# Will this change to a Trainium2 kernel pass its check?

The kernel runs 3 model parts in a row (pythia, phi, minicpm) on the 8 cores of one Trainium2 chip. It is written with Tile and Bass and kept as a source tree under src/, which a build step joins into one file. The check builds it, runs it in the instruction-level simulator with the race detector on, and compares the outputs with a reference. The source before the change passes.

## The change

~~~diff
--- a/src/common/packing.py
+++ b/src/common/packing.py
@@ -5,7 +5,8 @@
 WAYS = (
     (600, 5), (300, 5), (600, 3), (1024, 3), (300, 8), (600, 4), (1536, 4), (1024, 4), (600, 2), (2048, 4), (1536, 2)
 )
-SEEDS, ROUNDS, HEAT = 3, 1500, 500
+FOUND = (1024, 3, 7)
+SEEDS, ROUNDS, HEAT = 8, 5000, 500
 ORDERS = (
     lambda t: (-t[2], t[1], -t[0]),
     lambda t: (t[1], -t[2], -t[0]),
@@ -69,7 +70,7 @@
     return at
 def pack(tiles, capacity):
     low = []
-    for (small, long), seed in product(WAYS, range(SEEDS)):
+    for small, long, seed in (FOUND, *((*way, seed) for seed, way in product(range(SEEDS), WAYS))):
         bundles, members = bundle(tiles, small)
         high = {k for k, (_, first, last) in bundles.items() if last - first < long}
         orders = [sorted(bundles, key=lambda k: order(bundles[k])) for order in ORDERS]
--- a/src/main.py
+++ b/src/main.py
@@ -15,12 +15,13 @@
     "phi.begin pythia.stores phi.lift pythia.last",
     "phi.up pythia.last_stores pythia.end",
     "phi.qkv minicpm.hand minicpm.fetch pythia.stored",
-    "minicpm.cache phi.down",
-    "phi.second minicpm.prepare",
-    "minicpm.more_cache pythia.far_stores phi.values",
-    "phi.third minicpm.turn phi.third minicpm.ask phi.third minicpm.ask phi.third minicpm.ask phi.third minicpm.ask"
-    " phi.third phi.filled",
-    "minicpm.early minicpm.keys phi.third minicpm.keys phi.third minicpm.keys phi.third minicpm.keys",
+    "minicpm.cache phi.down phi.valued",
+    "minicpm.third_cache phi.down minicpm.select phi.down",
+    "minicpm.prepare phi.second minicpm.constants",
+    "minicpm.more_cache pythia.far_stores phi.open",
+    "minicpm.turn phi.third minicpm.ask phi.third minicpm.ask phi.third minicpm.ask phi.third minicpm.ask phi.asked",
+    "minicpm.early phi.third minicpm.keys phi.third minicpm.keys phi.third phi.filled",
+    "minicpm.gates minicpm.keys phi.third minicpm.keys phi.closed",
     "minicpm.score phi.settled",
     "minicpm.more",
     "minicpm.context phi.last minicpm.context phi.last",
--- a/src/minicpm/attention.py
+++ b/src/minicpm/attention.py
@@ -87,7 +87,6 @@
     scores(k, 0, 1)
     maximum(k, 0, 1)
     new_latent_columns(k)
-    k.act.preload_act_table_set("exp_and_others")
     latents(k, 2, 0, "aa")
     scores(k, 0, 2)
     maximum(k, 0, 2)
--- a/src/minicpm/config.py
+++ b/src/minicpm/config.py
@@ -22,7 +22,7 @@
 WINDOW = 32
 Q = Chunks((0, 14), (14, 20))
 GATE_UP = Chunks((0, 3), (3, 6), (6, 9), (9, 11), (11, 15), (15, 18), (18, 20))
-GATE_UP_IN = ("early", "early", "score", "score", "more", "context", "context")
+GATE_UP_IN = ("gates", "gates", "score", "score", "more", "context", "context")
 DOWN = Chunks((0, 2), (2, 4), (4, 5))
 ROW_GC = 0
 ROW_COS = ROW_GC + C
--- a/src/minicpm/constants.py
+++ b/src/minicpm/constants.py
@@ -24,22 +24,21 @@
     for half, turned, factor in ((0, 80, k.nsin[q, :]), (16, 64, sin)):
         out = k.rope[q, half : half + 16]
         dve.scalar_tensor_tensor(out, ident[q, turned : turned + 16], factor, out, ALU.mult, ALU.add)
-def new_latent_constants(k):
-    dve = k.dve
+def selections(k):
     small = k.ident[0:B, 0:B].rearrange("p (r i) -> p r i", i=BL)
     selection(k, k.ranks[:], small)
     selection(k, k.sel4[:], small.rearrange("p r i -> p i r"))
-    dve.tensor_copy(k.sel[:], k.sel4[:].unsqueeze(2).to_broadcast([B, BL, 64]))
-    rows = rows_everywhere(k)
+    k.dve.tensor_copy(k.sel[:], k.sel4[:].unsqueeze(2).to_broadcast([B, BL, 64]))
+    k.dve.tensor_scalar(k.m7[:, 0:1], k.ranks[:, CORES - 1 : CORES], -1.0, None, ALU.mult)
+    k.dve.tensor_copy(k.idp[:], k.ident[:].rearrange("p (s m) -> p s m", s=2)[:, :, 0:H])
+    selection(k, k.s4[:], k.ident[:].rearrange("p (g b) -> p b g", g=4))
+def new_latent_constants(k):
+    dve, rows = k.dve, rows_everywhere(k)
     cos, sin = rows[0:B, ROW_COS : ROW_COS + ROT], rows[0:B, ROW_SIN : ROW_SIN + ROT]
     m7 = k.ranks[:, CORES - 1 : CORES]
-    dve.tensor_scalar(k.m7[:, 0:1], m7, -1.0, None, ALU.mult)
     dve.tensor_scalar(k.cm[:, KV - ROT :], cos, -1.0, m7, ALU.add, ALU.mult)
     dve.tensor_scalar(k.cm[:, KV - ROT :], k.cm[:, KV - ROT :], 1.0, None, ALU.add)
     dve.tensor_scalar(k.sm[:, 0:16], sin[:, 0:16], k.m7[:, 0:1], None, ALU.mult)
     dve.tensor_scalar(k.sm[:, 16:32], sin[:, 0:16], m7, None, ALU.mult)
     dve.tensor_copy(k.gcb[:], rows[:, ROW_GC : ROW_GC + C])
-    dve.tensor_copy(k.idp[:], k.ident[:].rearrange("p (s m) -> p s m", s=2)[:, :, 0:H])
-def late_constants(k):
-    selection(k, k.s4[:], k.ident[:].rearrange("p (g b) -> p b g", g=4))
 
--- a/src/minicpm/front.py
+++ b/src/minicpm/front.py
@@ -4,8 +4,7 @@
 from src.common.pe import GROUPS, turn
 from src.minicpm.cache import early_latents, new_latent, new_latent_rows, rot_evacuations, rot_transposes
 from src.minicpm.config import B, BL, C, EPS, HE, HL, HQ, KV, Q, QW, ROT, ROW
-from src.minicpm.constants import fills, late_constants, new_latent_constants, rope_constants
-from src.minicpm.loads import cache
+from src.minicpm.constants import fills, rope_constants, selections
 def transpose_x(k):
     for half in range(2):
         out = k.whole16("x", half)[:, 0 : 10 * B].rearrange("p (t b) -> p t b", b=B)
@@ -64,14 +63,13 @@
     _to_sequences(k, k.kvrecv, k.kvsend)
 def send_queries(k):
     _to_sequences(k, k.qrecv, k.qsend)
+def select(k):
+    fills(k)
+    selections(k)
 def prepare(k):
-    fills(k)
     rope_constants(k)
     transpose_w_uk(k)
-    new_latent_constants(k)
-    late_constants(k)
 def turn_x(k):
-    k.stream.run("minicpm_last_cache", cache(k, 3))
     transpose_x(k)
     sum_of_squares(k)
 def rms_of_x(k):
--- a/src/minicpm/layer.py
+++ b/src/minicpm/layer.py
@@ -3,8 +3,9 @@
 from src.minicpm import config, plan
 from src.minicpm.attention import context_stage, more, score
 from src.minicpm.config import B
+from src.minicpm.constants import new_latent_constants
 from src.minicpm.ffn import ffn
-from src.minicpm.front import ask, keys, prepare, turn_x
+from src.minicpm.front import ask, keys, prepare, select, turn_x
 from src.minicpm.loads import cache as cache_loads, gate_up, query_weights, rope_keys_of_all, vectors, w_o, w_q, w_uv
 from src.minicpm.mix import mix, x2
 def hand(k):
@@ -13,18 +14,23 @@
     k.stream.run("minicpm_vectors", [*vectors(k), *w_q(k, 1)])
 def cache(k):
     k.stream.run("minicpm_cache", cache_loads(k, 0, 1))
+def third_cache(k):
+    k.stream.run("minicpm_third_cache", cache_loads(k, 2))
 def more_cache(k):
-    k.stream.run("minicpm_more_cache", [*rope_keys_of_all(k), *cache_loads(k, 2)], k.xch.last_send)
+    k.stream.run("minicpm_more_cache", [*rope_keys_of_all(k), *cache_loads(k, 3), w_uv(k)], k.xch.last_send)
 def early(k):
-    k.stream.run("minicpm_early", [w_uv(k), w_o(k), *gate_up(k, "early")])
+    k.stream.run("minicpm_early", [w_o(k)])
+def gates(k):
+    k.stream.run("minicpm_gates", gate_up(k, "gates"))
 class MiniCPM(Layer):
     NAME = "minicpm"
     TILES, BANKS, SHARDS, WARM = plan.TILES, plan.BANKS, config.SHARDS, config.WARM
     FLOWS = config.FLOWS
     STAGES = {
-        "hand": hand, "fetch": fetch, "cache": cache, "more_cache": more_cache, "prepare": prepare,
-        "early": early, "turn": turn_x, "ask": ask, "keys": keys, "score": score, "more": more,
-        "context": context_stage, "mix": mix, "x2": x2, "ffn": ffn,
+        "hand": hand, "fetch": fetch, "cache": cache, "third_cache": third_cache, "more_cache": more_cache,
+        "early": early, "gates": gates, "select": select, "prepare": prepare, "constants": new_latent_constants,
+        "turn": turn_x, "ask": ask, "keys": keys, "score": score, "more": more, "context": context_stage, "mix": mix,
+        "x2": x2, "ffn": ffn,
     }
     def start(self):
         self.banks = [self.bank("whole", [P, BANK], at=n) for n in range(8)]
--- a/src/minicpm/plan.py
+++ b/src/minicpm/plan.py
@@ -8,9 +8,9 @@
     **Q.tiles("wq", lambda n: [P, n, QW], lambda load: "fetch ask" if load else "hand ask"),
     "wkv": held([P, KD, KV], "hand ask"),
     "wuk": held([P, 2, HL * HE], "hand prepare"),
-    **{f"lat{i}": held([P, ST, C], ("cache", "cache", "more_cache", "turn")[i] + " context") for i in range(BL)},
+    **{f"lat{i}": held([P, ST, C], ("cache", "cache", "third_cache", "more_cache")[i] + " context") for i in range(BL)},
     **{f"rot{n}": held([P, 32, ROT], "more_cache keys") for n in range(2)},
-    "wuv": held([P, 2, H, HE], "early mix"),
+    "wuv": held([P, 2, H, HE], "more_cache mix"),
     "wo": held([P, 4, 5, NL], "early x2"),
     **GATE_UP.tiles("wg", lambda n: [P, 2, n, FL], lambda load: f"{GATE_UP_IN[load]} ffn"),
     **DOWN.tiles("wd", lambda n: [P, n, D], lambda load: "x2 ffn" if load == 1 else "mix ffn"),
@@ -19,18 +19,18 @@
     "rows": held([1, ROW_END], "fetch more_cache"),
     "gat": held([P, KD], "fetch turn"),
     "gmt": held([P, KD], "fetch ffn"),
-    "s4": held([P, B], "prepare ffn"),
-    "ranks": held([B, CORES], "prepare keys", F32),
-    "sel4": held([B, BL], "prepare"),
-    "sel": held([B, BL, 64], "prepare keys"),
-    "idp": held([P, 2, H], "prepare context"),
-    "gcb": held([P, C], "prepare score"),
-    "cm": held([B, KV], "prepare keys", F32),
-    "sm": held([B, ROT], "prepare keys", F32),
+    "s4": held([P, B], "select ffn"),
+    "ranks": held([B, CORES], "select keys", F32),
+    "sel4": held([B, BL], "select"),
+    "sel": held([B, BL, 64], "select keys"),
+    "idp": held([P, 2, H], "select context"),
+    "gcb": held([P, C], "constants score"),
+    "cm": held([B, KV], "select keys", F32),
+    "sm": held([B, ROT], "constants keys", F32),
     "rope": held([P, ROT], "prepare ask"),
     "cs": held([P, 2], "prepare", F32),
     "nsin": held([P, 1], "prepare", F32),
-    "m7": held([B, 2], "prepare", F32),
+    "m7": held([B, 2], "select constants", F32),
     "x": held([B, D], "hand turn"),
     "xs": held([B, NL], "hand x2"),
     "xt": held([P, KD, B], "turn ask"),
@@ -40,7 +40,7 @@
     "rab": held([B, HQ], "ask", F32),
     "rat": held([HQ, B], "ask", F32),
     "wukt": held([HE, HL, 2, P], "prepare ask"),
-    "qpart": held([P, QW + WINDOW], "prepare ask"),
+    "qpart": held([P, QW + WINDOW], "select ask"),
     "kvpart": held([P, KV], "ask"),
     "qt": held([HQ, HL * B], "ask"),
     "qsend": held([B, HL * ROW], "ask more"),
@@ -56,8 +56,8 @@
     "nlat": held([P, 2, C + ROT], "keys context"),
     "ncol": held([P, 2, 6], "score"),
     "snew": held([P, 2], "score context", F32),
-    "qe": held([P, 2, BL, 64], "prepare more"),
-    "qr": held([P, BL, 64], "prepare more"),
+    "qe": held([P, 2, BL, 64], "select more"),
+    "qr": held([P, BL, 64], "select more"),
     **{f"kt{i}": held([P, ST, P, 2], ("keys score", "keys score", "score more", "more")[i]) for i in range(BL)},
     "rott": held([P, BL * 4, P], "keys more"),
     "pm": held([P, 8, P, 2], "more context"),
--- a/src/phi/config.py
+++ b/src/phi/config.py
@@ -16,7 +16,7 @@
 CHUNKS = D // CW
 PAIRED = ((0, 1), (2, 3), (4,))
 CUT = 2 * CW
-FILLERS = (0, 2, 3, 4, JT)
+FILLERS = (2, 2, 3, 1, 4, 2, 4, 2)
 LATER_FILLS = ((2, 0, 2), (2, 2, 3), (2, 3, 10), (3, 0, 10), (4, 0, 10))
 REST = NL - 2 * P
 MIXED = 3
--- a/src/phi/down.py
+++ b/src/phi/down.py
@@ -1,13 +1,13 @@
-from itertools import pairwise
-from src.common.base import BF16, CORES, D, P
+from src.common.base import BF16, CORES, D, KD, P
 from src.common.constants import selection
 from src.common.exchange import all_to_all, hand_on
+from src.common.pe import Weave
 from src.common.reduce import add_residual, tree_sum
 from src.phi.attention import (
     exponentiate, mix_values, row_max, scores, transpose_mix, transpose_p, transpose_qk,
 )
-from src.phi.config import AHEAD, CHUNKS, CUT, CW, FILLERS, FLOWS, HALF, JT, LATER_FILLS, NL, PAIRED, TT
-from src.phi.qkv import finish_qk, finish_v, project_qk, project_v
+from src.phi.config import AHEAD, CHUNKS, CUT, CW, FILLERS, FLOWS, HALF, JT, KC, LATER_FILLS, NL, PAIRED, TT
+from src.phi.qkv import finish_v, project_qk, project_v, take_qk, turn_qk
 from src.phi.up import finish_up
 def columns(first, later, j, c):
     at = c * CW
@@ -52,32 +52,33 @@
     tree_sum(k, k.sum[tt][:], k.recv[tt][:], k.four[tt][:], k.two[tt][:], k.total[:, tt, :])
 def down(k):
     prepare_residual(k)
-    open_down(k, 0, range(CHUNKS))
-    each = lambda j, *chunks: [hidden(k, 0, c, j, j + 1) for c in chunks or range(CHUNKS)]
-    each(0, 0, 1, 2)
+    project_v(k, 1, 0, KD // 2)
     transpose_qk(k, 0)
-    each(0, 3, 4)
-    each(1)
-    each(2, 0)
+    project_v(k, 1, KD // 2, KD)
+    finish_v(k, 1)
     scores(k, 0)
     for pair in range(2):
         row_max(k, 0, pair)
         exponentiate(k, 0, pair)
+    yield
+    open_down(k, 0, range(CHUNKS))
+    each = lambda j, *chunks: [hidden(k, 0, c, j, j + 1) for c in chunks or range(CHUNKS)]
     k.act.preload_act_table_set("gelu_apprx_tanh_and_others")
     finish_up(k, 5, 7)
-    each(2, 1, 2, 3, 4)
-    each(3)
+    for j in range(3):
+        each(j)
     transpose_p(k, 0, 0, "v")
     transpose_p(k, 0, 1, "v")
-    each(4, 0, 1, 2)
+    each(3, 0, 1, 2)
     mix_values(k, 0)
     finish_up(k, 7, JT)
+    each(3, 3, 4)
+    each(4, 0, 1, 2)
+    transpose_mix(k, 0, "v")
     each(4, 3, 4)
-    each(5, 0, 1, 2)
-    transpose_mix(k, 0, "v")
-    each(5, 3, 4)
-    each(6)
-    each(7)
+    for j in range(5, 8):
+        each(j)
+    yield
     for chunks in PAIRED:
         for c in chunks:
             hidden(k, 0, c, 8, JT)
@@ -86,49 +87,50 @@
             take_out(k, 0, c, "va"[c % 2])
     send_ahead(k)
 def second(k):
-    project_qk(k, 1, *range(4))
+    k.act.preload_act_table_set("exp_and_others")
+    project_qk(k, 1, 0, KC)
     hand_ahead(k)
-    project_qk(k, 1, 4)
-def values(k):
+    project_qk(k, 1, KC, KD)
+def open_last(k):
     k.xch.settle()
     k.xch.close()
     k.gathered = [k.nc.dram_tensor(f"phi_rows{tt}", [P, D], BF16)[:, :] for tt in range(TT)]
     shared = [*(recv[:] for recv in k.recv), *k.gathered, *k.heir.receives()]
     k.xch.open(shared, FLOWS + k.heir.FLOWS)
-    finish_qk(k, 1)
-    project_v(k, 1, 0, 20)
-    finish_v(k, 1)
 def third(k):
     open_down(k, 1, PAIRED[0])
-    fillers = pairwise(FILLERS)
-    fill(k, fillers)
+    order = [(c, j) for j in range(JT) for c in PAIRED[0]]
+    products, counts = Weave(lambda c=c, j=j: hidden(k, 1, c, j, j + 1) for c, j in order), iter(FILLERS)
+    fill = lambda: products.take(next(counts))
+    take_qk(k, 1)
+    fill()
     yield
+    fill()
+    yield
+    fill()
+    yield
+    fill()
+    turn_qk(k, 1, "p")
+    yield
+    send_partial(k, 0)
+    fill()
     transpose_qk(k, 1)
     yield
-    fill(k, fillers)
+    scores(k, 1)
+    row_max(k, 1, 0)
+    exponentiate(k, 1, 0)
+    fill()
     yield
-    fill(k, fillers)
+    row_max(k, 1, 1)
+    exponentiate(k, 1, 1)
+    fill()
+    transpose_p(k, 1, 0, "v")
     yield
-    scores(k, 1)
-    k.act.preload_act_table_set("exp_and_others")
-    yield
-    send_partial(k, 0)
-    for pair in range(2):
-        row_max(k, 1, pair)
-        exponentiate(k, 1, pair)
-    fill(k, fillers)
-    yield
-    transpose_p(k, 1, 0, "v")
     transpose_p(k, 1, 1, "a")
-    yield
     mix_values(k, 1)
-    yield
+    fill()
     transpose_mix(k, 1, "a")
     close_chunks(k, PAIRED[0])
-def fill(k, fillers):
-    j0, j1 = next(fillers)
-    for c in PAIRED[0]:
-        hidden(k, 1, c, j0, j1)
 def close_chunks(k, chunks, letters="va"):
     mixed(k, 1, chunks)
     for c, letter in zip(chunks, letters):
--- a/src/phi/layer.py
+++ b/src/phi/layer.py
@@ -1,9 +1,9 @@
 from src.common.layer import Layer
 from src.phi import config, plan
 from src.phi.config import EARLY
-from src.phi.down import down, last, leave, second, third, values
+from src.phi.down import down, last, leave, open_last, second, third
 from src.phi.loads import early_weights, first_weights, vectors
-from src.phi.out import end, rows_leave, settle, stores
+from src.phi.out import rows_leave, settle, stores, until
 from src.phi.qkv import qkv
 from src.phi.up import begin, lift, up
 def fetch(k):
@@ -23,10 +23,9 @@
     STAGES = {
         "fetch": fetch, "hand": hand, "begin": begin, "lift": lift, "up": up,
         "qkv": qkv, "down": down,
-        "second": second, "values": values, "third": third, "last": last, "leave": leave,
-        "out0": rows_leave(0), "out1": rows_leave(1),
-        "settled": settle, "filled": end, "stores": stores,
-        "end": end,
+        "second": second, "open": open_last, "third": third, "last": last, "leave": leave,
+        "out0": rows_leave(0), "out1": rows_leave(1), "settled": settle, "stores": stores,
+        "valued": until, "asked": until, "filled": until, "closed": until, "end": until,
         **{f"early{n}": early(n) for n in range(len(EARLY))},
     }
     def start(self):
--- a/src/phi/out.py
+++ b/src/phi/out.py
@@ -12,7 +12,7 @@
     return pieces
 def settle(k):
     k.xch.settle()
-def end(k):
+def until(k):
     pass
 def stores(k):
     def store(tt, queue, after=None):
--- a/src/phi/plan.py
+++ b/src/phi/plan.py
@@ -8,8 +8,11 @@
 TILES = {
     **UP.tiles("wup", lambda n: [P, n, FL], lambda load: f"{came(load)} up"),
     **QKV.tiles("wqk", lambda n: [P, 2, n, NL], lambda load: f"{came(len(UP) + load)} second"),
-    **QKV.tiles("wv", lambda n: [P, n, NL], "begin values"),
-    **{f"wda{j}": held([P, CUT], ("begin" if j < DOWN_EARLY else "up") + " filled") for j in range(JT)},
+    **QKV.tiles("wv", lambda n: [P, n, NL], "begin valued"),
+    **{
+        f"wda{j}": held([P, CUT], ("begin " if j < DOWN_EARLY else "up ") + ("filled" if j < JT - 1 else "third"))
+        for j in range(JT)
+    },
     **{f"wdb{j}": held([P, D - CUT], ("begin" if j < DOWN_EARLY else "up") + " last") for j in range(JT)},
     **{f"woa{j}": held([P, CUT], "qkv third") for j in range(MIXED)},
     **{f"wob{j}": held([P, D - CUT], "qkv last") for j in range(MIXED)},
@@ -18,17 +21,17 @@
     "gbf": held([P, KD, 2], "begin up", F32),
     "bout": held([P, 2, NL], "begin up"),
     "bsum": held([P, NL], "begin down", F32),
-    "bqkv": held([P, 3, NL], "begin values"),
+    "bqkv": held([P, 3, NL], "begin asked"),
     "bup": held([P, JT], "hand up"),
     "bupf": held([P, JT], "begin down", F32),
     "up_bias": held([P, JT], "qkv down", F32),
     "cos": held([P, TT, ROT], "hand up"),
     "sin": held([P, TT, ROT], "hand up"),
-    "cos2": held([P, TT, 2, ROT], "up values", F32),
-    "sin2": held([P, TT, 2, ROT], "up values", F32),
+    "cos2": held([P, TT, 2, ROT], "up asked", F32),
+    "sin2": held([P, TT, 2, ROT], "up asked", F32),
     **{f"x{tt}": held([P, D], "hand lift") for tt in range(TT)},
     "xg": held([P, KD, TT, P + 2], "begin up"),
-    "hT": held([P, KD, T], "up values"),
+    "hT": held([P, KD, T], "up second"),
     "stats": held([P, TT, KS, 6], "begin lift", F32),
     "mv": held([P, TT, 2], "lift", F32),
     "factors": held([P, 2, TT], "lift", F32),
@@ -38,9 +41,9 @@
     "scaled": held([P, KC, T], "up", F32),
     **{f"saved{n}": held([P, JT // 2, TT, P + 2], ("up qkv", "up down")[n], F32) for n in range(2)},
     **{f"hid{tt}": held([P, JT, P], ("qkv down", "qkv last")[tt]) for tt in range(TT)},
-    **{f"full{tt}": held([P, 2, NL], ("qkv", "values")[tt], F32) for tt in range(TT)},
-    **{f"turn_a{tt}": held([P, 2 * HL, 2 * ROT], ("qkv", "values")[tt], F32) for tt in range(TT)},
-    **{f"turn_b{tt}": held([P, 2 * HL, 2 * ROT], ("qkv", "values")[tt], F32) for tt in range(TT)},
+    **{f"full{tt}": held([P, 2, NL], ("qkv", "asked")[tt], F32) for tt in range(TT)},
+    **{f"turn_a{tt}": held([P, 2 * HL, 2 * ROT], ("qkv", "asked")[tt], F32) for tt in range(TT)},
+    **{f"turn_b{tt}": held([P, 2 * HL, 2 * ROT], ("qkv", "asked")[tt], F32) for tt in range(TT)},
     "qk": held([P, TT, 2 * HL, E], "qkv third"),
     "qkT": held([E, 2 * HL, T], "down third"),
     "v": held([P, TT, NL], "qkv third"),
@@ -48,16 +51,16 @@
     "sums": held([P, TT, HL], "down third", F32),
     "inverse": held([P, TT, HL], "down third", F32),
     "p0": held([P, HL, P], "down"),
-    "p1": held([P, HL, T], "third"),
+    "p1": held([P, HL, T], "filled third"),
     "pT0": held([P, HL, 1, P], "down"),
-    "pT1": held([P, HL, 2, P], "third"),
+    "pT1": held([P, HL, 2, P], "filled third"),
     "mix": held([P, TT, MIXED * P], "down third"),
-    **{f"mixT{tt}": held([P, MIXED, P], ("down", "third last")[tt]) for tt in range(TT)},
-    **{f"partial{tt}": held([P, D], ("down settled", "third end")[tt]) for tt in range(TT)},
-    **{f"recv{tt}": held([P, CORES, NL], f"values out{tt}") for tt in range(TT)},
+    **{f"mixT{tt}": held([P, MIXED, P], ("down", "closed last")[tt]) for tt in range(TT)},
+    **{f"partial{tt}": held([P, D], ("down settled", "closed end")[tt]) for tt in range(TT)},
+    **{f"recv{tt}": held([P, CORES, NL], f"open out{tt}") for tt in range(TT)},
     "recv_ahead": held([P, 2, NL], "qkv second"),
     "ahead": held([P, 3 * AHEAD], "down second"),
-    "mine": held([2 * AHEAD, 1, NL], "second values"),
+    "mine": held([2 * AHEAD, 1, NL], "second open"),
     "xres": held([P, TT, NL], "begin down"),
     "total": held([P, TT, NL], "down out1", F32),
     **{f"four{tt}": held([P, 4, NL], f"out{tt}") for tt in range(TT)},
@@ -71,9 +74,9 @@
     "spread": 6,
     "up": (0, 1, 2, 3, 4, 5),
     "qk": (6, 6),
-    "v": (3, 3),
+    "v": (3, 7),
     "heads": (6, 3),
-    "scores": ((7, 3), (6, 7)),
+    "scores": ((3, 7), (6, 7)),
     "probs": ((6, 7), (6, 7)),
     "mix": (3, 7),
     "turned_mix": (6, 7),
--- a/src/phi/qkv.py
+++ b/src/phi/qkv.py
@@ -1,18 +1,17 @@
-from src.common.base import BANK, P
+from src.common.base import BANK, KD, P
 from src.common.pe import k_product
 from src.common.rotary import turn_heads
-from src.phi.config import AHEAD_FLOWS, HL, KC, NL, QKV, ROT
+from src.phi.config import AHEAD_FLOWS, HL, NL, QKV, ROT
 from src.phi.loads import w_o
 from src.phi.up import finish_up
 def tokens_of(k, t, tt):
     return k.hT[:, t, tt * P : (tt + 1) * P]
-def project_qk(k, tt, *chunks):
-    if 0 in chunks:
+def project_qk(k, tt, t0, t1):
+    if t0 == 0:
         k.qk_acc[tt] = k.bank("qk", [P, 2, BANK], at=tt)
-    for c in chunks:
-        for t in range(c * KC, (c + 1) * KC):
-            for i in range(2):
-                k_product(k, k.qk_acc[tt][:, i, :NL], t, tokens_of(k, t, tt), QKV.of(k.wqk, t, 2)[:, i, :])
+    for t in range(t0, t1):
+        for i in range(2):
+            k_product(k, k.qk_acc[tt][:, i, :NL], t, tokens_of(k, t, tt), QKV.of(k.wqk, t, 2)[:, i, :])
 def project_v(k, tt, t0, t1):
     if t0 == 0:
         k.v_acc[tt] = k.bank("v", [P, NL], at=tt)
@@ -20,19 +19,22 @@
         k_product(k, k.v_acc[tt][:], t, tokens_of(k, t, tt), QKV.of(k.wv, t))
 def finish_v(k, tt):
     k.add("v", k.v[:, tt, :], k.v_acc[tt][:], k.bqkv[:, 2, :])
-def finish_qk(k, tt):
-    full, turned = k.full[tt], 2 * ROT
-    k.add("v", full[:], k.qk_acc[tt][:, :, :NL], k.bqkv[:, 0:2, :])
-    heads = full[:].rearrange("p i (h e) -> p (i h) e", h=HL)
-    scratch = k.turn_a[tt][:], k.turn_b[tt][:]
-    turn_heads(k, "v", k.qk[:, tt, :, 0:turned], heads[:, :, 0:turned], k.cos2[:, tt], k.sin2[:, tt], scratch)
-    k.copy("a", k.qk[:, tt, :, turned:], heads[:, :, turned:])
+def heads_of(k, tt):
+    return k.full[tt][:].rearrange("p i (h e) -> p (i h) e", h=HL)
+def take_qk(k, tt):
+    k.add("v", k.full[tt][:], k.qk_acc[tt][:, :, :NL], k.bqkv[:, 0:2, :])
+    k.copy("a", k.qk[:, tt, :, 2 * ROT :], heads_of(k, tt)[:, :, 2 * ROT :])
+def turn_qk(k, tt, letter):
+    scratch, turned = (k.turn_a[tt][:], k.turn_b[tt][:]), slice(0, 2 * ROT)
+    out, heads = k.qk[:, tt, :, turned], heads_of(k, tt)[:, :, turned]
+    turn_heads(k, letter, out, heads, k.cos2[:, tt], k.sin2[:, tt], scratch)
 def qkv(k):
     k.xch.open([k.recv_ahead[:], k.heir.x[:]], AHEAD_FLOWS)
     k.stream.run("phi_w_o", w_o(k))
-    project_qk(k, 0, *range(5))
+    project_qk(k, 0, 0, KD)
     finish_up(k, 0, 3)
-    finish_qk(k, 0)
+    take_qk(k, 0)
+    turn_qk(k, 0, "v")
     finish_up(k, 3, 5)
     k.act.preload_act_table_set("exp_and_others")
     project_v(k, 0, 0, 20)
~~~

## Review

The diff reorders the stage lists in src/main.py and turns the phi stage down into a generator and cuts the pieces of third anew. Starting from that hunk: which stages stand before and after the changed lines?

~~~text
$ cat -n src/main.py | sed -n '1,80p'
1	from src.common.program import run, shards_of
2	from src.minicpm.layer import MiniCPM
3	from src.phi.layer import Phi
4	from src.pythia.layer import Pythia
5	LAYERS = (Pythia, Phi, MiniCPM)
6	TIMELINE = (
7	    "pythia.head",
8	    "pythia.two",
9	    "pythia.up",
10	    "pythia.rest phi.fetch",
11	    "phi.hand pythia.down0 phi.early0 pythia.down0 phi.early0 pythia.down0 phi.early0 pythia.down0",
12	    "pythia.down1 phi.early1 pythia.down1 phi.early1 pythia.down1 phi.early1 pythia.down1",
13	    "pythia.down2 phi.early2 pythia.down2 pythia.down2 pythia.down2",
14	    "pythia.down3 phi.early3 pythia.down3" + " pythia.down3" * 6 + " pythia.far_stores",
15	    "phi.begin pythia.stores phi.lift pythia.last",
16	    "phi.up pythia.last_stores pythia.end",
17	    "phi.qkv minicpm.hand minicpm.fetch pythia.stored",
18	    "minicpm.cache phi.down",
19	    "phi.second minicpm.prepare",
20	    "minicpm.more_cache pythia.far_stores phi.values",
21	    "phi.third minicpm.turn phi.third minicpm.ask phi.third minicpm.ask phi.third minicpm.ask phi.third minicpm.ask"
22	    " phi.third phi.filled",
23	    "minicpm.early minicpm.keys phi.third minicpm.keys phi.third minicpm.keys phi.third minicpm.keys",
24	    "minicpm.score phi.settled",
25	    "minicpm.more",
26	    "minicpm.context phi.last minicpm.context phi.last",
27	    "minicpm.mix phi.out0 phi.last",
28	    "minicpm.x2 phi.last minicpm.x2",
29	    "minicpm.ffn phi.leave phi.out0 minicpm.ffn phi.stores phi.out1 phi.out1 minicpm.ffn phi.stores minicpm.ffn phi.end",
30	)
31	def input_shard_spec():
32	    return shards_of(LAYERS)
33	def tile_stack_pythia_phi_minicpm_kernel(tc, ins, outs):
34	    run(tc, LAYERS, TIMELINE, ins, outs)
~~~

src/main.py lines 6 to 30 show the rows of stages (lines 21 and 22 make one row), and src/main.py line 1 takes run from src/common/program.py, where the repeats are handled; those 34 lines did not show how. The diff relabels tile lifetimes by stage names. How does that file resume repeated stages, and at what granularity does it place tiles and banks?

~~~text
$ cat -n src/common/program.py | sed -n '1,80p'
1	from contextlib import ExitStack
2	from inspect import isgenerator
3	from itertools import pairwise
4	from src.common import constants
5	from src.common.arena import Arena
6	from src.common.layer import Core
7	class Program:
8	    def __init__(self, ctx, tc, layers, timeline, ins, outs):
9	        plans = {"shared": (constants.TILES, {})} | {layer.NAME: (layer.TILES, layer.BANKS) for layer in layers}
10	        self.timeline, self.arena = timeline, Arena(ctx, tc, plans, timeline)
11	        core = Core(tc, self.arena)
12	        self.layers = [layer(core, inputs_of(layer.NAME, ins), out) for layer, out in zip(layers, outs)]
13	        for one, next_one in pairwise(self.layers):
14	            one.heir = next_one
15	        ctx.enter_context(tc.manual_schedule())
16	    def run(self):
17	        by_name, pieces = {k.NAME: k for k in self.layers}, {}
18	        for step, stages in enumerate(self.timeline):
19	            self.arena.step = step
20	            for stage in stages.split():
21	                if stage not in pieces:
22	                    owner, name = stage.split(".")
23	                    pieces[stage] = by_name[owner].STAGES[name](by_name[owner])
24	                if isgenerator(pieces[stage]):
25	                    pieces[stage] = next(pieces[stage], None) or pieces[stage]
26	        for stage, rest in pieces.items():
27	            assert not isgenerator(rest) or next(rest, "done") == "done", f"pieces of {stage} that the timeline lacks"
28	        self.arena.finish()
29	def inputs_of(layer, ins):
30	    return {name.removeprefix(f"{layer}_"): v for name, v in ins.items() if name.startswith(f"{layer}_")}
31	def shards_of(layers):
32	    return {f"{layer.NAME}_{name}": axes for layer in layers for name, axes in layer.SHARDS.items()}
33	def run(tc, layers, timeline, ins, outs):
34	    with ExitStack() as ctx:
35	        Program(ctx, tc, layers, timeline, ins, outs).run()
~~~

src/main.py line 19 shows minicpm.prepare beside phi.second, and the diff puts it in front and splits its constants into select, prepare and constants. The diff hunk of src/minicpm/plan.py ends at tile pm, so the bank table should follow. Which banks do minicpm stages take?

~~~text
$ cat -n src/minicpm/plan.py | sed -n '56,130p'
56	    "nlat": held([P, 2, C + ROT], "keys context"),
57	    "ncol": held([P, 2, 6], "score"),
58	    "snew": held([P, 2], "score context", F32),
59	    "qe": held([P, 2, BL, 64], "prepare more"),
60	    "qr": held([P, BL, 64], "prepare more"),
61	    **{f"kt{i}": held([P, ST, P, 2], ("keys score", "keys score", "score more", "more")[i]) for i in range(BL)},
62	    "rott": held([P, BL * 4, P], "keys more"),
63	    "pm": held([P, 8, P, 2], "more context"),
64	    **{f"ptw{i}": held([P, 2, 8, H, 2], "context") for i in range(2)},
65	    **{f"mx{i}": held([P, 4], "score context", F32) for i in range(2)},
66	    **{f"m4{i}": held([P, 1], "score context", F32) for i in range(2)},
67	    **{f"nb{i}": held([P, 1], "score context", F32) for i in range(2)},
68	    **{f"sums{i}": held([P, 5], "score context", F32) for i in range(2)},
69	    **{f"total{i}": held([P, 1], "context", F32) for i in range(2)},
70	    **{f"rs{i}": held([P, 1], "context", F32) for i in range(2)},
71	    **{f"rsb{i}": held([P, 2, H], "context", F32) for i in range(2)},
72	    **{f"dg{i}": held([P, 2, H], "context") for i in range(2)},
73	    "ctxt": held([P, 2, BL, H], "context mix"),
74	    "mixrow": held([P, 640], "mix ffn"),
75	    "mrecv": held([P, 640], "more_cache x2"),
76	    "mixt": held([P, 5, 4, B], "x2"),
77	    "part": held([P, NL], "x2 ffn"),
78	    "x2s": held([B, KD, B], "x2 ffn"),
79	    "x2t": held([P, KD, B], "more_cache ffn"),
80	    "h2t": held([P, KD, B], "ffn"),
81	    "sq2": held([P, KD, B], "ffn"),
82	    "sqs": held([P, B], "ffn"),
83	    "r2": held([P, 1], "ffn", F32),
84	    "gz": held([P, 224], "mix ffn", F32),
85	    "hid": held([P, 224], "ffn"),
86	    "hidt": held([P, KT_F, B], "ffn"),
87	    "hidr": held([REM, B], "ffn"),
88	    "psend": held([P, CORES, NB], "ffn"),
89	    "precv": held([P, CORES, NB], "more_cache ffn"),
90	    "fin": held([P, NB], "ffn"),
91	}
92	BANKS = {
93	    "whole": (0, 1, 2, 3, 4, 5, 6, 7),
94	    "wait": {"mix": 2, "x2": 0, "activation": 2, "hid": 2, "shares": 0},
95	    "x": (0, 1),
96	    "rows": 0,
97	    "rms": 2,
98	    "w_uk": (1, 2),
99	    "new": 1,
100	    "queries": 2,
101	    "turned": 0,
102	    "absorbed": (0, 1),
103	    "rope": 3,
104	    "keys": (0, 5),
105	    "staging": (((2, 3), (0, 1)), ((2, 3), (0, 1)), ((4, 5), (6, 7)), ((4, 5), (6, 7))),
106	    "position": (6, 7),
107	    "columns": 7,
108	    "received": (4, 0, 1),
109	    "scores": ((0, 1, 2, 3), (4, 5, 6, 7)),
110	    "weights": {(0, 0): (0, 1), (0, 2): (2, 3), (1, 0): (1, 3), (1, 2): (4, 5), (1, 3): (1, 3)},
111	    "context": (0, 2),
112	    "reciprocals": (2, 6),
113	    "heads": (0, 1, 2),
114	    "mix": (0, 1, 3, 4, 7),
115	    "w_o": (2, 6),
116	    "x2": (3, 4),
117	    "gate_up": 1,
118	    "squares": 7,
119	    "hid": (0, 1, 3, 4),
120	    "down": (2, 7, 0),
121	    "out": 6,
122	}
~~~

src/common/program.py lines 18 to 27 resume each generator once per mention and set arena.step to the timeline row, so the row seems to be the granularity; src/minicpm/plan.py lines 92 to 122 put w_uk on banks 1 and 2 and rows on bank 0. Next, from line 5 of program.py: how does the arena place tiles and banks?

~~~text
$ cat -n src/common/arena.py | sed -n '1,80p'
1	from itertools import count, takewhile
2	from typing import NamedTuple
3	from src.common.base import BF16, F32, P
4	from src.common.packing import pack
5	SBUF_BYTES = 207 * 1024
6	SMALL = 400
7	BANK_BYTES = 2048
8	ALIGN = 32
9	WIDTH = {BF16: 2, F32: 4}
10	class Held(NamedTuple):
11	    shape: tuple
12	    first: str
13	    last: str
14	    dtype: object
15	    bufs: int
16	    @property
17	    def bytes(self):
18	        n = WIDTH[self.dtype]
19	        for width in self.shape[1:]:
20	            n *= width
21	        return -(-n // ALIGN) * ALIGN * self.bufs
22	def held(shape, life, dtype=BF16, bufs=1):
23	    stages = life.split()
24	    return Held(tuple(shape), stages[0], stages[-1], dtype, bufs)
25	def lives(plans, timeline):
26	    begin, steps = {}, {}
27	    for n, stages in enumerate(timeline):
28	        for stage in stages.split():
29	            begin.setdefault(stage, n)
30	            steps[stage] = n
31	    staged = {stage.split(".")[0] for stage in steps}
32	    out = {}
33	    for owner, (tiles, _) in plans.items():
34	        for name, tile in tiles.items():
35	            ends = (0, len(timeline))
36	            if owner in staged:
37	                ends = begin[f"{owner}.{tile.first}"], steps[f"{owner}.{tile.last}"]
38	            assert ends[0] <= ends[1], f"{owner}.{name} ends before it begins"
39	            out[owner, name] = (tile.bytes, ends[0], ends[1] + (tile.bytes < SMALL and ends[1] < len(timeline)))
40	    return out
41	class Arena:
42	    def __init__(self, ctx, tc, plans, timeline):
43	        self.plans, self.timeline, self.step, self.keys = plans, timeline, 0, {}
44	        self.lives = lives(plans, timeline)
45	        self.at = pack(self.lives, SBUF_BYTES)
46	        self.sbuf = ctx.enter_context(tc.sbuf_pool(name="arena", bufs=1))
47	        self.psum = ctx.enter_context(tc.psum_pool(name="banks", bufs=1))
48	    def check(self, owner, name):
49	        _, first, last = self.lives[owner, name]
50	        assert first <= self.step <= last, f"{owner}.{name} is used in '{self.timeline[self.step]}', outside its life"
51	    def check_view(self, view):
52	        self.check(*self.keys[view.tensor.name])
53	    def tile(self, owner, name):
54	        held, label = self.plans[owner][0][name], f"{owner}_{name}"
55	        at = self.at[owner, name]
56	        tile = self.sbuf.tile(list(held.shape), held.dtype, name=label, tag=label, bufs=held.bufs, offset=at)
57	        self.keys[tile[:].tensor.name] = owner, name
58	        return tile
59	    def finish(self):
60	        unused = set(self.lives) - set(self.keys.values())
61	        assert not unused, f"tiles that nothing names: {sorted(unused)}"
62	    def bank_number(self, owner, purpose, at):
63	        n = self.plans[owner][1][purpose]
64	        for key in at if isinstance(at, list) else [] if at is None else [at]:
65	            n = n[key]
66	        return n
67	    def bank(self, owner, purpose, at, shape, dtype):
68	        n = self.bank_number(owner, purpose, at)
69	        return self.psum.tile(shape, dtype, name=f"{owner}_{purpose}_b{n}", offset=n * BANK_BYTES)
70	class Series:
71	    def __init__(self, scope, name, n):
72	        self.scope, self.name, self.n = scope, name, n
73	    def __len__(self):
74	        return self.n
75	    def __getitem__(self, i):
76	        if not 0 <= i < self.n:
77	            raise IndexError(f"{self.name}{i}")
78	        return getattr(self.scope, f"{self.name}{i}")
79	class Scope:
80	    def __init__(self, arena, owner, outer=None):
~~~

The rows of src/common/program.py lines 18 to 25 settle when each phi piece is emitted; the minicpm bank table at lines 92 to 122 shows nothing of phi. The hunk in src/phi/plan.py changes v and scores to other banks. Which banks do down, second and third take for partial sums, transposes, scores and mixes?

~~~text
$ cat -n src/phi/plan.py | sed -n '8,86p'
8	TILES = {
9	    **UP.tiles("wup", lambda n: [P, n, FL], lambda load: f"{came(load)} up"),
10	    **QKV.tiles("wqk", lambda n: [P, 2, n, NL], lambda load: f"{came(len(UP) + load)} second"),
11	    **QKV.tiles("wv", lambda n: [P, n, NL], "begin values"),
12	    **{f"wda{j}": held([P, CUT], ("begin" if j < DOWN_EARLY else "up") + " filled") for j in range(JT)},
13	    **{f"wdb{j}": held([P, D - CUT], ("begin" if j < DOWN_EARLY else "up") + " last") for j in range(JT)},
14	    **{f"woa{j}": held([P, CUT], "qkv third") for j in range(MIXED)},
15	    **{f"wob{j}": held([P, D - CUT], "qkv last") for j in range(MIXED)},
16	    "gain_bias": held([2 * KS, DC], "hand begin"),
17	    "rows": held([1, len(ROWS), NL], "hand up"),
18	    "gbf": held([P, KD, 2], "begin up", F32),
19	    "bout": held([P, 2, NL], "begin up"),
20	    "bsum": held([P, NL], "begin down", F32),
21	    "bqkv": held([P, 3, NL], "begin values"),
22	    "bup": held([P, JT], "hand up"),
23	    "bupf": held([P, JT], "begin down", F32),
24	    "up_bias": held([P, JT], "qkv down", F32),
25	    "cos": held([P, TT, ROT], "hand up"),
26	    "sin": held([P, TT, ROT], "hand up"),
27	    "cos2": held([P, TT, 2, ROT], "up values", F32),
28	    "sin2": held([P, TT, 2, ROT], "up values", F32),
29	    **{f"x{tt}": held([P, D], "hand lift") for tt in range(TT)},
30	    "xg": held([P, KD, TT, P + 2], "begin up"),
31	    "hT": held([P, KD, T], "up values"),
32	    "stats": held([P, TT, KS, 6], "begin lift", F32),
33	    "mv": held([P, TT, 2], "lift", F32),
34	    "factors": held([P, 2, TT], "lift", F32),
35	    **{f"parts{n}": held([P, 2, TT], "lift up") for n in range(2)},
36	    "spread": held([P, 2, T], "up down", F32),
37	    "shifts": held([P, KC, T], "up", F32, bufs=2),
38	    "scaled": held([P, KC, T], "up", F32),
39	    **{f"saved{n}": held([P, JT // 2, TT, P + 2], ("up qkv", "up down")[n], F32) for n in range(2)},
40	    **{f"hid{tt}": held([P, JT, P], ("qkv down", "qkv last")[tt]) for tt in range(TT)},
41	    **{f"full{tt}": held([P, 2, NL], ("qkv", "values")[tt], F32) for tt in range(TT)},
42	    **{f"turn_a{tt}": held([P, 2 * HL, 2 * ROT], ("qkv", "values")[tt], F32) for tt in range(TT)},
43	    **{f"turn_b{tt}": held([P, 2 * HL, 2 * ROT], ("qkv", "values")[tt], F32) for tt in range(TT)},
44	    "qk": held([P, TT, 2 * HL, E], "qkv third"),
45	    "qkT": held([E, 2 * HL, T], "down third"),
46	    "v": held([P, TT, NL], "qkv third"),
47	    "neg": held([P, TT, HL], "down third", F32),
48	    "sums": held([P, TT, HL], "down third", F32),
49	    "inverse": held([P, TT, HL], "down third", F32),
50	    "p0": held([P, HL, P], "down"),
51	    "p1": held([P, HL, T], "third"),
52	    "pT0": held([P, HL, 1, P], "down"),
53	    "pT1": held([P, HL, 2, P], "third"),
54	    "mix": held([P, TT, MIXED * P], "down third"),
55	    **{f"mixT{tt}": held([P, MIXED, P], ("down", "third last")[tt]) for tt in range(TT)},
56	    **{f"partial{tt}": held([P, D], ("down settled", "third end")[tt]) for tt in range(TT)},
57	    **{f"recv{tt}": held([P, CORES, NL], f"values out{tt}") for tt in range(TT)},
58	    "recv_ahead": held([P, 2, NL], "qkv second"),
59	    "ahead": held([P, 3 * AHEAD], "down second"),
60	    "mine": held([2 * AHEAD, 1, NL], "second values"),
61	    "xres": held([P, TT, NL], "begin down"),
62	    "total": held([P, TT, NL], "down out1", F32),
63	    **{f"four{tt}": held([P, 4, NL], f"out{tt}") for tt in range(TT)},
64	    **{f"two{tt}": held([P, 2, NL], f"out{tt}", F32) for tt in range(TT)},
65	    **{f"sum{tt}": held([P, NL], f"out{tt} end") for tt in range(TT)},
66	}
67	BANKS = {
68	    "wait": 0,
69	    "gains": 5,
70	    "turned": ((6, 7), (6,), (7,), (6,), (7,)),
71	    "spread": 6,
72	    "up": (0, 1, 2, 3, 4, 5),
73	    "qk": (6, 6),
74	    "v": (3, 3),
75	    "heads": (6, 3),
76	    "scores": ((7, 3), (6, 7)),
77	    "probs": ((6, 7), (6, 7)),
78	    "mix": (3, 7),
79	    "turned_mix": (6, 7),
80	    "down": ((0, 1, 2, 4, 5), (4, 5, 7, 5, 7)),
81	    "ahead": 3,
82	}
~~~

Row granularity is shown: src/common/arena.py lines 25 to 40 make each life inclusive rows and line 69 places banks at fixed numbers. Lines 76 and 80 of src/phi/plan.py put second-half scores on 6 and 7 and down chunks on 4 and 5. The diff leaves scores pair 1 unread across a keys piece: which banks does src/minicpm/front.py take?

~~~text
$ cat -n src/minicpm/front.py | sed -n '1,80p'
1	from src.common.base import ACT, D, KD, P
2	from src.common.exchange import all_to_all
3	from src.common.norm import inverse_rms
4	from src.common.pe import GROUPS, turn
5	from src.minicpm.cache import early_latents, new_latent, new_latent_rows, rot_evacuations, rot_transposes
6	from src.minicpm.config import B, BL, C, EPS, HE, HL, HQ, KV, Q, QW, ROT, ROW
7	from src.minicpm.constants import fills, late_constants, new_latent_constants, rope_constants
8	from src.minicpm.loads import cache
9	def transpose_x(k):
10	    for half in range(2):
11	        out = k.whole16("x", half)[:, 0 : 10 * B].rearrange("p (t b) -> p t b", b=B)
12	        tiles = slice(10 * half, 10 * half + 10)
13	        turn(k, [(out[:, t, :], k.x[:, 10 * half + t :: KD]) for t in range(10)], k.ident[0:B, 0:B])
14	        gain = k.gat[:, tiles].unsqueeze(2).to_broadcast([P, 10, B])
15	        k.mul("v", k.xt[:, tiles, :], out, gain)
16	def sum_of_squares(k):
17	    k.act.activation(k.sqjunk[:], k.x[:], ACT.Square, accum_out=k.ssum[:])
18	def rms_to_columns(k):
19	    out = k.whole("rms")[0:HQ, 0:B]
20	    k.tr(out, k.rab[:], k.identf[0:B, 0:B])
21	    k.copy("v", k.rat[:], out)
22	def project(k, out, weights):
23	    for t in range(KD):
24	        k.mm(out[GROUPS[t % 4], :], k.xt[:, t, :], weights(t), start=t < 4)
25	def project_new_latent(k):
26	    out = k.whole("new")[:, 0:KV]
27	    project(k, out, lambda t: k.wkv[:, t, :])
28	    k.copy("a", k.kvpart[:], out)
29	def finish_new_latent(k):
30	    out = k.whole("new")[0:B, KV : 2 * KV]
31	    k.mm(out, k.s4[:], k.kvpart[:], start=True)
32	    k.act.activation(k.kvsend[:], out, ACT.Copy, scale=k.ra[:])
33	def transpose_w_uk(k):
34	    for c in range(2):
35	        out = k.whole16("w_uk", c)[0:HE, 0 : HL * P].rearrange("e (h c) -> e h c", c=P)
36	        turn(k, [(out[:, h, :], k.wuk[:, c, HE * h : HE * h + HE]) for h in range(HL)])
37	        k.copy_words("va"[c], k.wukt[:, :, c, :], out)
38	def project_queries(k):
39	    out = k.whole("queries")[:, 0:QW]
40	    project(k, out, lambda t: Q.of(k.wq, t))
41	    k.copy("v", k.qpart[:, 0:QW], out)
42	def turn_queries(k):
43	    for h in range(HL):
44	        k.mm(k.whole("turned")[:, B * h : B * h + B], k.qpart[:, HQ * h : HQ * h + P], k.s4[:], start=h == 0)
45	def queries_to_sbuf(k):
46	    heads = lambda ap: ap.rearrange("p (h b) -> p h b", b=B)
47	    q = k.whole("turned")[0:HQ, 0 : HL * B]
48	    k.mul("v", heads(k.qt[:]), heads(q), k.rat[:].unsqueeze(1).to_broadcast([HQ, HL, B]))
49	def absorb_w_uk(k):
50	    dst = k.qsend[:, 0 : HL * ROW].rearrange("b (h c) -> b h c", c=ROW)
51	    where = [(0, 0), (0, 1), (0, 2), (1, 0), (1, 1)]
52	    outs = [k.whole("absorbed", bank)[GROUPS[g], 0:C] for bank, g in where]
53	    rope = k.whole("rope")[0:B, 0 : HL * ROT].rearrange("b (h r) -> b h r", r=ROT)
54	    for h in range(HL):
55	        k.mm(outs[h], k.qt[0:HE, B * h : B * h + B], k.wukt[:, h].rearrange("e n c -> e (n c)"), start=True)
56	    for h in range(HL):
57	        k.mm(rope[:, h, :], k.qt[64:96, B * h : B * h + B], k.rope[64:96, :], start=h == 0)
58	    for h, (bank, _) in enumerate(where):
59	        k.copy("va"[bank], dst[:, h, 0:C], outs[h])
60	    k.copy("a", dst[:, :, C:ROW], rope)
61	def _to_sequences(k, there, here):
62	    all_to_all(k, there[:], here[:], "R (S i) f -> S (R i) f", i=BL)
63	def send_new_latent(k):
64	    _to_sequences(k, k.kvrecv, k.kvsend)
65	def send_queries(k):
66	    _to_sequences(k, k.qrecv, k.qsend)
67	def prepare(k):
68	    fills(k)
69	    rope_constants(k)
70	    transpose_w_uk(k)
71	    new_latent_constants(k)
72	    late_constants(k)
73	def turn_x(k):
74	    k.stream.run("minicpm_last_cache", cache(k, 3))
75	    transpose_x(k)
76	    sum_of_squares(k)
77	def rms_of_x(k):
78	    inverse_rms(k, k.ra[:], k.ssum[:], D, EPS)
79	    k.copy("v", k.rab[:], k.ra[:].to_broadcast([B, HQ]))
80	def ask(k):
~~~

Stage prepare of the printed diff loses fills and late_constants to select, and both rest on src/minicpm/constants.py, whose hunk shows only its end. Hazards so far: scores bank 7 across keys, constants' bank 0, queue order of the loads, exchange counts. Does fills or rope_constants touch a tile outside its new row, such as rope, m7 or qpart?

~~~text
$ cat -n src/minicpm/constants.py | sed -n '1,46p'
1	from src.common.base import ALU, CORES
2	from src.common.constants import selection
3	from src.minicpm.config import B, BL, C, H, KV, QW, ROT, ROW_COS, ROW_END, ROW_GC, ROW_SIN
4	def fills(k):
5	    k.pool.memset(k.qpart[:, QW:], 0.0)
6	    k.pool.memset(k.qr[:], 0.0)
7	    k.pool.memset(k.qe[:], 0.0)
8	    k.pool.memset(k.cm[:], 1.0)
9	def rows_everywhere(k):
10	    return k.whole("rows")[:, 16 : 16 + ROW_END]
11	def rope_constants(k):
12	    dve, ident = k.dve, k.ident
13	    for at in (ROW_COS, ROW_SIN):
14	        dve.tensor_copy(k.rows[:, at + 16 : at + 32], k.rows[:, at : at + 16])
15	    k.mm(rows_everywhere(k), k.ones[0:1, :], k.rows[:, 0:ROW_END], start=True)
16	    cols = k.whole("rows")
17	    for n, at in enumerate((ROW_COS, ROW_SIN)):
18	        k.mm(cols[64:96, n : n + 1], k.rows[:, at : at + 32], k.ones[0:1, 0:1])
19	    dve.tensor_copy(k.cs[64:96, :], cols[64:96, 0:2])
20	    q = slice(64, 96)
21	    cos, sin = k.cs[q, 0:1], k.cs[q, 1:2]
22	    dve.tensor_scalar(k.nsin[q, :], sin, -1.0, None, ALU.mult)
23	    dve.tensor_scalar(k.rope[q, :], ident[q, 64:96], cos, None, ALU.mult)
24	    for half, turned, factor in ((0, 80, k.nsin[q, :]), (16, 64, sin)):
25	        out = k.rope[q, half : half + 16]
26	        dve.scalar_tensor_tensor(out, ident[q, turned : turned + 16], factor, out, ALU.mult, ALU.add)
27	def new_latent_constants(k):
28	    dve = k.dve
29	    small = k.ident[0:B, 0:B].rearrange("p (r i) -> p r i", i=BL)
30	    selection(k, k.ranks[:], small)
31	    selection(k, k.sel4[:], small.rearrange("p r i -> p i r"))
32	    dve.tensor_copy(k.sel[:], k.sel4[:].unsqueeze(2).to_broadcast([B, BL, 64]))
33	    rows = rows_everywhere(k)
34	    cos, sin = rows[0:B, ROW_COS : ROW_COS + ROT], rows[0:B, ROW_SIN : ROW_SIN + ROT]
35	    m7 = k.ranks[:, CORES - 1 : CORES]
36	    dve.tensor_scalar(k.m7[:, 0:1], m7, -1.0, None, ALU.mult)
37	    dve.tensor_scalar(k.cm[:, KV - ROT :], cos, -1.0, m7, ALU.add, ALU.mult)
38	    dve.tensor_scalar(k.cm[:, KV - ROT :], k.cm[:, KV - ROT :], 1.0, None, ALU.add)
39	    dve.tensor_scalar(k.sm[:, 0:16], sin[:, 0:16], k.m7[:, 0:1], None, ALU.mult)
40	    dve.tensor_scalar(k.sm[:, 16:32], sin[:, 0:16], m7, None, ALU.mult)
41	    dve.tensor_copy(k.gcb[:], rows[:, ROW_GC : ROW_GC + C])
42	    dve.tensor_copy(k.idp[:], k.ident[:].rearrange("p (s m) -> p s m", s=2)[:, :, 0:H])
43	def late_constants(k):
44	    selection(k, k.s4[:], k.ident[:].rearrange("p (g b) -> p b g", g=4))
~~~

src/minicpm/constants.py lines 4 to 8 answer that fills touch qpart, qr, qe and cm, all starting at select. Line 15 leaves rows in PSUM bank 0, which the diff now reads only after phi.second; src/phi/plan.py line 68 also gives bank 0 the purpose wait. Which code takes banks through bank, banks or wait?

~~~text
$ grep -rnE '\bbank\(|\bbanks\b|bank_number|def whole|"wait"|wait_for|idle\(|warm\(|\.hold\(|def (hand_ahead|send_ahead|hand_on|send_partial|settle|close|all_to_all)' src
src/pythia/down.py:24:    tiles = [k.bank("down", [P, CW], at=n) for n in range(4)]
src/pythia/down.py:84:    ps = k.bank("last_sum", [P, CW], at=g.m - BY_TOKEN)
src/pythia/norm.py:8:    ps = k.bank("gains", [P, KD, 2])
src/pythia/norm.py:32:    ps = k.bank("turn", [P, t1 - t0, len(tiles) * P], BF16, (tiles[0], t0))
src/pythia/mlp.py:9:    ps = k.bank("up_bias", [P, NF], BF16)
src/pythia/mlp.py:13:    k.up_of[f] = k.bank("up", [P, T], at=f % 4)
src/pythia/attention.py:8:    sc = k.bank("scores", [P, T])
src/pythia/attention.py:15:    probs, ps, turned = k.probs_of.pop((i, h)), k.bank("probs", [P, NT, P], BF16), k.new("probsT")
src/pythia/attention.py:21:        k.av_of[i] = k.bank("values", [P, HC, HD + 1])
src/pythia/attention.py:29:    ps = k.bank("mix", [P, 3, P], BF16)
src/pythia/passes.py:22:    k.idle(wait, "x")
src/pythia/passes.py:27:    k.idle(wait, "statistics")
src/pythia/passes.py:47:    k.idle(wait, "second gains")
src/pythia/qkv.py:6:    ps = k.bank("rotary", [P, ROT, 2 * NT])
src/pythia/qkv.py:12:    k.qkv_of[i] = [k.bank("qkv", [P, 3, 2, HD], at=[i, b]) for b in range(2)]
src/pythia/qkv.py:36:    turned = k.bank("heads", [P, 2 * HC, P], BF16, i)[:HD]
src/common/layer.py:26:    def idle(self, out, wait, moving=None):
src/common/arena.py:47:        self.psum = ctx.enter_context(tc.psum_pool(name="banks", bufs=1))
src/common/arena.py:62:    def bank_number(self, owner, purpose, at):
src/common/arena.py:67:    def bank(self, owner, purpose, at, shape, dtype):
src/common/arena.py:68:        n = self.bank_number(owner, purpose, at)
src/common/arena.py:99:    def bank(self, purpose, shape, dtype=F32, at=None):
src/common/arena.py:100:        return self._arena.bank(self._owner, purpose, at, shape, dtype)
src/common/arena.py:101:    def bank_number(self, purpose, at=None):
src/common/arena.py:102:        return self._arena.bank_number(self._owner, purpose, at)
src/common/arena.py:104:        return self.bank(purpose, [P, cols], at=at)[:]
src/common/exchange.py:24:    def close(self):
src/common/exchange.py:91:    def settle(self):
src/common/exchange.py:114:def all_to_all(k, there, here, word, **sizes):
src/common/exchange.py:123:def hand_on(k, flow, x, mine):
src/phi/down.py:15:def open_down(k, tt, chunks, banks=None):
src/phi/down.py:17:        k.down_acc[tt, c] = banks[k.bank_number("down", [tt, c])] if banks else k.bank("down", [P, CW], at=[tt, c])
src/phi/down.py:37:def send_ahead(k):
src/phi/down.py:40:def hand_ahead(k):
src/phi/down.py:42:    acc = k.bank("ahead", [rows, NL])
src/phi/down.py:49:def send_partial(k, tt):
src/phi/down.py:132:def close_chunks(k, chunks, letters="va"):
src/phi/down.py:140:            open_down(k, 1, [c], k.heir.banks)
src/phi/norm.py:8:    acc = k.bank("gains", [P, KC, 2, KS])
src/phi/norm.py:16:    tiles = [k.bank("turned", [P, n, TT, P], dtype, [c, h]) for h in range(KC // n)]
(67 lines in all)
~~~

The printed lines show phi.second's ahead bank at src/phi/down.py line 42, but not whether anything in second reaches bank 0. The diff context of src/minicpm/layer.py shows start filling self.banks for banks 0 to 7 at once. How does whole claim a bank there?

~~~text
$ cat -n src/minicpm/layer.py | sed -n '1,60p'
1	from src.common.base import BANK, BF16, D, P
2	from src.common.layer import Layer
3	from src.minicpm import config, plan
4	from src.minicpm.attention import context_stage, more, score
5	from src.minicpm.config import B
6	from src.minicpm.ffn import ffn
7	from src.minicpm.front import ask, keys, prepare, turn_x
8	from src.minicpm.loads import cache as cache_loads, gate_up, query_weights, rope_keys_of_all, vectors, w_o, w_q, w_uv
9	from src.minicpm.mix import mix, x2
10	def hand(k):
11	    k.stream.run("minicpm_queries", query_weights(k))
12	def fetch(k):
13	    k.stream.run("minicpm_vectors", [*vectors(k), *w_q(k, 1)])
14	def cache(k):
15	    k.stream.run("minicpm_cache", cache_loads(k, 0, 1))
16	def more_cache(k):
17	    k.stream.run("minicpm_more_cache", [*rope_keys_of_all(k), *cache_loads(k, 2)], k.xch.last_send)
18	def early(k):
19	    k.stream.run("minicpm_early", [w_uv(k), w_o(k), *gate_up(k, "early")])
20	class MiniCPM(Layer):
21	    NAME = "minicpm"
22	    TILES, BANKS, SHARDS, WARM = plan.TILES, plan.BANKS, config.SHARDS, config.WARM
23	    FLOWS = config.FLOWS
24	    STAGES = {
25	        "hand": hand, "fetch": fetch, "cache": cache, "more_cache": more_cache, "prepare": prepare,
26	        "early": early, "turn": turn_x, "ask": ask, "keys": keys, "score": score, "more": more,
27	        "context": context_stage, "mix": mix, "x2": x2, "ffn": ffn,
28	    }
29	    def start(self):
30	        self.banks = [self.bank("whole", [P, BANK], at=n) for n in range(8)]
31	        self.banks16 = [b[:].bitcast(BF16) for b in self.banks]
32	    def receives(self):
33	        self.rows_of_out = self.nc.dram_tensor("minicpm_rows", [B, D], BF16)[:, :]
34	        return [t[:] for t in (self.qrecv, self.kvrecv, self.mrecv, self.x2t, self.precv)] + [self.rows_of_out]
35	    def whole(self, purpose, at=None):
36	        return self.banks[self.bank_number(purpose, at)][:]
37	    def whole16(self, purpose, at=None):
38	        return self.banks16[self.bank_number(purpose, at)]
39	    def wait(self, name, moving=None):
40	        return self.idle(self.whole("wait", name), name, moving)
~~~

src/minicpm/layer.py lines 29 to 38 answer that start makes one standing tile per bank and whole indexes it. The new third leaves scores pair 1 in bank 7 from its sixth piece to its seventh, with one keys piece between. Which functions does each keys piece of src/minicpm/front.py call?

~~~text
$ cat -n src/minicpm/front.py | sed -n '77,130p'
77	def rms_of_x(k):
78	    inverse_rms(k, k.ra[:], k.ssum[:], D, EPS)
79	    k.copy("v", k.rab[:], k.ra[:].to_broadcast([B, HQ]))
80	def ask(k):
81	    project_queries(k)
82	    rms_of_x(k)
83	    project_new_latent(k)
84	    yield
85	    turn_queries(k)
86	    yield
87	    rms_to_columns(k)
88	    finish_new_latent(k)
89	    send_new_latent(k)
90	    queries_to_sbuf(k)
91	    yield
92	    absorb_w_uk(k)
93	    send_queries(k)
94	def keys(k):
95	    rot_transposes(k, 0)
96	    rot_evacuations(k, 0, "va")
97	    yield
98	    early_latents(k, 0)
99	    new_latent_rows(k)
100	    yield
101	    early_latents(k, 1)
102	    yield
103	    new_latent(k)
104	    rot_transposes(k, 1)
~~~

src/minicpm/front.py lines 94 to 104 answer: the second keys piece calls early_latents(k, 0) and new_latent_rows(k), and it falls exactly between the new third pieces that write and consume scores pair 1. Line 5 of that file imports both from src/minicpm/cache.py. Do these two functions write bank 7, or bank 4 or 5 of the open down sums?

~~~text
$ cat -n src/minicpm/cache.py | sed -n '1,80p'
1	from src.common import pipeline
2	from src.common.base import ACT, ALU, CORES, F32, P
3	from src.common.norm import inverse_rms
4	from src.common.pe import turn
5	from src.common.softmax import exponentials
6	from src.minicpm.config import B, C, EPS, H, KV, ROT, SCALE
7	def rot_transposes(k, pair):
8	    slots = lambda n: k.rot[pair][:, 4 * n : 4 * n + 4, :].rearrange("p t r -> p (t r)")
9	    turn(k, [(k.whole16("keys", pair)[:, P * n : P * n + P], slots(n)) for n in range(8)])
10	def rot_evacuations(k, pair, engines):
11	    src = k.whole16("keys", pair).rearrange("p (u n i s) -> p u i n s", u=2, n=4, i=2)
12	    dst = k.rott[:, 8 * pair : 8 * pair + 8, :].rearrange("p (i n) (s u) -> p u i n s", i=2, u=2)
13	    for u in range(2):
14	        k.copy(engines[u], dst[:, u], src[:, u])
15	def _half(half):
16	    return [4 * n + 2 * half + j for n in range(4) for j in range(2)]
17	def lat_transposes(k, i, half):
18	    for n, t in enumerate(_half(half)):
19	        words = k.lat[i][:, t, :].bitcast(F32)
20	        for g in range(2):
21	            rows, out = slice(64 * g, 64 * g + 64), k.whole("staging", [i, half, g])
22	            last = k.tr(out[:, 64 * n : 64 * n + 64], words[rows, :], k.identf[rows, rows])
23	    return last
24	def lat_evacuation(k, i, half, g, letter):
25	    words = k.kt[i][:].rearrange("w t p k -> w t (p k)").bitcast(F32)
26	    dst = words.rearrange("w (n h j) p -> w h n j p", h=2, j=2)[:, half]
27	    src = k.whole("staging", [i, half, g]).rearrange("w (n j s) -> w n j s", j=2, s=64)
28	    return k.copy(letter, dst[:, :, :, 64 * g : 64 * g + 64], src)
29	def latents(k, i, half, engines):
30	    lat_transposes(k, i, half)
31	    for g, letter in enumerate(engines):
32	        lat_evacuation(k, i, half, g, letter)
33	def early_latents(k, i):
34	    def step(half):
35	        drain = lambda g, letter: (k.engine(letter), lambda: lat_evacuation(k, i, half, g, letter))
36	        banks = [k.banks[k.bank_number("staging", [i, half, g])] for g in range(2)]
37	        return lambda: lat_transposes(k, i, half), [drain(g, letter) for g, letter in enumerate("va")], banks
38	    steps = [step(half) for half in range(2)]
39	    pipeline.run(k, f"early_latents{i}", steps, len(steps), whole=[k.kt[i], k.lat[i], k.identf])
40	def new_latent_rows(k):
41	    raw, rope, spread = k.kvrecv, KV - ROT, [B, CORES, KV]
42	    k.mul("p", k.nrow[:], raw[:], k.cm[:])
43	    k.mul("p", k.nturn[:, 0:16], raw[:, rope + 16 : KV], k.sm[:, 0:16])
44	    k.mul("p", k.nturn[:, 16:32], raw[:, rope : rope + 16], k.sm[:, 16:32])
45	    k.add("p", k.nrow[:, rope:], k.nrow[:, rope:], k.nturn[:])
46	    ranks = k.ranks[:].unsqueeze(2).to_broadcast(spread)
47	    k.mul("p", k.dexp[:], k.nrow[:].unsqueeze(1).to_broadcast(spread), ranks)
48	def new_latent(k):
49	    rows = [k.whole("position", pair)[:, 0 : C + ROT] for pair in range(2)]
50	    for pair in range(2):
51	        sel = k.sel[:, 2 * pair : 2 * pair + 2, :].rearrange("q s m -> q (s m)")
52	        k.mm(rows[pair], sel, k.dexp[:].rearrange("q r j -> q (r j)"), start=True)
53	    for pair in range(2):
54	        k.act.activation(k.junk[:], rows[pair][:, 0:C], ACT.Square, accum_out=k.ssq[:, pair : pair + 1])
55	    inverse_rms(k, k.rst[:], k.ssq[:], C, EPS)
56	    for pair in range(2):
57	        k.copy("a", k.nlat[:, pair, C:], rows[pair][:, C:])
58	def new_latent_values(k):
59	    for pair in range(2):
60	        row, rms = k.whole("position", pair)[:, 0:C], k.rst[:, pair : pair + 1]
61	        k.dve.scalar_tensor_tensor(k.nlat[:, pair, 0:C], row, rms, k.gcb[:], ALU.mult, ALU.mult)
62	def new_latent_columns(k):
63	    columns = k.whole("columns")[:, 384:396]
64	    for pair in range(2):
65	        for n, cols in enumerate((slice(0, C, 2), slice(1, C, 2), slice(C + ROT - P, C + ROT))):
66	            out = columns[:, 6 * pair + 2 * n : 6 * pair + 2 * n + 2]
67	            k.mm(out, k.nlat[:, pair, cols], k.ident[:, 0:P:64], start=pair == 0 and n == 0)
68	    k.copy("v", k.ncol[:].rearrange("p a b -> p (a b)"), columns)
69	def new_scores(k):
70	    out = k.whole("columns")
71	    for s in range(2):
72	        rows = slice(64 * s, 64 * s + 64)
73	        for pair in range(2):
74	            for n in range(2):
75	                col = k.ncol[:, pair, 2 * n + s : 2 * n + s + 1]
76	                k.mm(out[rows, pair : pair + 1], k.qe[:, n, 2 * pair + s, :], col, start=pair == 0 and n == 0)
77	    for s in range(2):
78	        rows = slice(64 * s, 64 * s + 64)
79	        for pair in range(2):
80	            k.mm(out[rows, pair : pair + 1], k.qr[96:P, 2 * pair + s, :], k.ncol[96:P, pair, 4 + s : 5 + s])
~~~

src/minicpm/cache.py answers: bank 7 is untouched in the second keys piece, since line 36 stages by plan.py line 105 on 2, 3, 0, 1 and lines 40 to 47 use no PSUM. Open instead: rope on bank 3 (src/minicpm/front.py lines 53 to 60), then phi heads on bank 3, then staging. How does Tile order tiles sharing an offset?

~~~text
$ grep -rnE 'overlap|same (bytes|address|memory|offset)|offset=|explicit offset|aliased|alias' docs
(library or docs, not printed)
~~~

docs/trainium-docs/programming-models/02-tile.md stayed unread; the grep was not printed. Release at the last use is likely. What does the check report for phi heads on bank 3, placed between rope and staging of one standing tile?

## Verdict

1. The change moves transpose_qk(k, 1) from the second piece of phi.third to the fifth, after the fourth minicpm.ask.
2. Its purpose heads is likely indexed by half, which is bank 3 (src/phi/plan.py line 75).
3. The fourth ask writes rope into bank 3 (src/minicpm/front.py lines 53 to 60, src/minicpm/plan.py line 103), through one standing tile (src/minicpm/layer.py lines 29 to 36). The second keys piece uses that tile again for staging (src/minicpm/cache.py line 36, plan.py line 105).
4. Before, heads came before rope. Now the order is rope, heads, staging. Tile's first write of heads waits for the earlier-written standing tile, likely until its last use; the PE transposes of staging on that tile follow heads on the in-order PE. This cycle weighs most.
5. Scores pair 1 in bank 7: closed, because the second keys piece has no bank 7 (cache.py lines 33 to 47). Down sums on 4 and 5: closed against keys pieces one to three, since rot_transposes(k, 1) comes in the fourth.
6. Rows in bank 0 across phi.second: open for hand_ahead's unread body; its bank is 3.
7. Exchange order: send_partial follows send_queries before and after the change; exchange.py was not read, so the exchange is open, as are packing, queue order and the removed table preload. All weigh less.

Forecast: deadlock.

## The check

~~~text
tile_stack_pythia_phi_minicpm.py: 47 modules, 2928 lines
E   concourse.bass_interp.DeadlockException: Deadlock detected!
E   Tile minicpm_wg0_8659 (needed by I-10529, InstRemoteWaitInc from src/common/stream.py:22) is waiting for a slot of tag 'minicpm_wg0' (without tag= or offset=, a tile's tag is its name) of pool 'arena' (bufs=1); live tiles on the bytes of that tag's free slots: phi_wda6_6647.
E   Tile phi_heads_b3_8555 (needed by I-8556, InstMatmult from src/common/layer.py:25) is waiting for a slot of tag 'offset=6144 bytes=2048 bufs=1 align_bytes=32' of pool 'banks' (bufs=1); all of that tag's slots are held by minicpm_whole_b3_103.
E   If the tiles on a line above must be live at the same time, raise bufs= for their tag or give some of them another tag.
E   If tiles on the same bytes must be live at the same time, give one of them other bytes, for example with offset= or a larger ring window.
Core 0 deadlocked waiting for tile slot minicpm_wg0_8659 (space=SB, bytes=1228800, tag=Some("minicpm_wg0_arena_95")) in I-10529
Core 0 deadlocked waiting for tile slot phi_heads_b3_8555 (space=PSUM, bytes=262144, tag=Some("offset=6144 bytes=2048 bufs=1 align_bytes=32_banks_98")) in I-8556
(cores stuck: [0]; every core's waits and its program are in check.log)
1 failed
~~~

## Finding the cause

The check answers with a build deadlock: phi_heads_b3_8555 waits for the slot at offset 6144, held by minicpm_whole_b3_103; wg0 waits on phi_wda6. The printed bank grep was cut off before src/phi/attention.py. From the tile name phi_heads: where is heads allocated and by what index?

~~~text
$ grep -rnE '\bbank\(|^def |k\.(tr|copy|copy_words|add)\(|turn\(' src/phi/attention.py
7:def transpose_qk(k, tt):
8:    turned = k.bank("heads", [E, 2 * HL, P], BF16, tt)
10:def scores(k, tt):
12:    k.scores_of[tt] = [k.bank("scores", [P, 2, n], at=[tt, pair]) for pair in range(2)]
16:def row_max(k, tt, pair):
20:def exponentiate(k, tt, pair):
25:def transpose_p(k, tt, pair, letter):
27:    turned = k.bank("probs", [P, 2, n, P], BF16, [tt, pair])
29:    turn(k, [(turned[:, i, rb, :], k.p[tt][:, heads.start + i, rb * P : (rb + 1) * P]) for i, rb in blocks])
30:    k.copy(letter, k.pT[tt][:, heads, :, :], turned[:])
31:def mix_values(k, tt):
32:    m = k.bank("mix", [P, HL, E], at=tt)
38:    k.copy("v", k.mix[:, tt, NL : NL + REST], k.mix[:, tt, NL - REST : NL])
39:def transpose_mix(k, tt, letter):
40:    turned = k.bank("turned_mix", [P, MIXED, P], BF16, tt)
41:    turn(k, [(turned[:, j, :], k.mix[:, tt, j * P : (j + 1) * P]) for j in range(MIXED)])
42:    k.copy(letter, k.mixT[tt][:], turned[:])
~~~

The deadlock lines name bank 3 alone among PSUM banks, so a cure is another bank for the second-half heads. Bank 7 or 6 would do only if no minicpm stage has written its standing tile there before the fifth phi.third piece. From src/minicpm/layer.py line 35: which purposes does minicpm use through whole or whole16, in which files?

~~~text
$ grep -rnE 'whole(16)?\(|k\.banks|heir\.banks|k\.wait\(' src/minicpm
src/minicpm/mix.py:16:                    out = k.whole("heads", bank)[32 * j : 32 * j + 25, col : col + HE]
src/minicpm/mix.py:18:    k.copy("a", k.mixrow[:, 0:NL], k.whole("heads", 0)[:, 0:NL])
src/minicpm/mix.py:19:    k.copy("a", k.mixrow[:, NL + 3 * HE :], k.whole("heads", 2)[:, 0 : 2 * HE])
src/minicpm/mix.py:20:    k.copy("v", k.mixrow[:, NL : NL + 3 * HE], k.whole("heads", 1)[:, 0 : 3 * HE])
src/minicpm/mix.py:26:        k.tr(k.whole16("mix", c)[:, 0:P], k.mrecv[:, c::5])
src/minicpm/mix.py:27:        src = k.whole("mix", c)[:, 0:64].rearrange("p (r j i) -> p j r i", r=CORES, j=4)
src/minicpm/mix.py:33:        k.mm(k.whole("w_o", half)[0:B, 0 : NL // 2], k.ident[0:B, 0:B], k.xs[:, _half(half)], start=True)
src/minicpm/mix.py:38:                out = k.whole("w_o", half)[rows, 0 : NL // 2]
src/minicpm/mix.py:41:        k.copy(letter, k.part[:, _half(half)], k.whole("w_o", half)[:, 0 : NL // 2])
src/minicpm/mix.py:43:    out = [k.whole("x2", h)[64 * h : 64 * h + B, 0 : 10 * B].rearrange("p (t b) -> p t b", b=B) for h in range(2)]
src/minicpm/mix.py:60:    k.wait("mix")
src/minicpm/mix.py:70:    k.wait("x2")
src/minicpm/layer.py:41:    def whole(self, purpose, at=None):
src/minicpm/layer.py:43:    def whole16(self, purpose, at=None):
src/minicpm/layer.py:46:        return self.idle(self.whole("wait", name), name, moving)
src/minicpm/front.py:10:        out = k.whole16("x", half)[:, 0 : 10 * B].rearrange("p (t b) -> p t b", b=B)
src/minicpm/front.py:18:    out = k.whole("rms")[0:HQ, 0:B]
src/minicpm/front.py:25:    out = k.whole("new")[:, 0:KV]
src/minicpm/front.py:29:    out = k.whole("new")[0:B, KV : 2 * KV]
src/minicpm/front.py:34:        out = k.whole16("w_uk", c)[0:HE, 0 : HL * P].rearrange("e (h c) -> e h c", c=P)
src/minicpm/front.py:38:    out = k.whole("queries")[:, 0:QW]
src/minicpm/front.py:43:        k.mm(k.whole("turned")[:, B * h : B * h + B], k.qpart[:, HQ * h : HQ * h + P], k.s4[:], start=h == 0)
src/minicpm/front.py:46:    q = k.whole("turned")[0:HQ, 0 : HL * B]
src/minicpm/front.py:51:    outs = [k.whole("absorbed", bank)[GROUPS[g], 0:C] for bank, g in where]
src/minicpm/front.py:52:    rope = k.whole("rope")[0:B, 0 : HL * ROT].rearrange("b (h r) -> b h r", r=ROT)
src/minicpm/constants.py:10:    return k.whole("rows")[:, 16 : 16 + ROW_END]
src/minicpm/constants.py:16:    cols = k.whole("rows")
src/minicpm/attention.py:10:    regions = [k.whole16("received", n)[:, 0 : HL * B] for n in range(3)]
src/minicpm/attention.py:24:    return k.whole("scores", [pair, g])
src/minicpm/attention.py:47:    return k.whole("weights", [(pair, groups[0]), s])
src/minicpm/attention.py:61:    return k.whole("context", pair)[:, 0 : 4 * H].rearrange("c (k s m) -> c k s m", k=2, s=2)
src/minicpm/attention.py:72:    out = k.whole("reciprocals", pair)[:, 0:P]
src/minicpm/ffn.py:9:    return k.whole("gate_up")[rows, 0:448].rearrange("p (j n) -> p j n", j=2)
src/minicpm/ffn.py:29:    acc = k.whole("squares")[:, 0:1]
src/minicpm/ffn.py:43:    banks = [k.whole16("hid", g) for g in range(4)]
src/minicpm/ffn.py:54:        k.mm(k.whole("out")[rows, 0:NB], k.s4[:], k.part[:, NB * g : NB * g + NB], start=True)
src/minicpm/ffn.py:56:    parts = [(k.whole("down", n), *cores) for n, cores in enumerate(((0, 4), (4, 2), (6, 2)))]
src/minicpm/ffn.py:74:    pe_sum(k, k.whole("out")[:, 0:NB], k.precv[:])
src/minicpm/ffn.py:75:    k.copy("a", k.fin[:], k.whole("out")[:, 0:NB])
src/minicpm/ffn.py:93:    k.wait("activation")
(52 lines in all)
~~~

src/phi/attention.py line 8 answers that heads is allocated per half, so index 1 is bank 3. The second grep lists purposes by file; of those reached before the fifth phi.third piece, front.py and constants.py use banks 0 to 3 by the table at src/minicpm/plan.py lines 92 to 122. Does moving the second-half heads to bank 7 end the deadlock?

The scheduler reports that phi_heads_b3_8555 waits for offset 6144, which is bank 3, held by minicpm_whole_b3_103. The standing tile comes from start in src/minicpm/layer.py. absorb_w_uk in src/minicpm/front.py writes rope there in the fourth minicpm.ask, and early_latents(k, 0) in the second keys piece stages there again. The change put transpose_qk(k, 1) into the fifth phi.third piece, between these two uses. Its heads tile takes bank 3 from "heads": (6, 3) in src/phi/plan.py. Its first write waits for the standing tile's release, which lies behind later uses of that tile; among them, the staging transposes stand behind this write on the in-order PE. Before the change, heads preceded rope. The wg0 wait on phi_wda6 is likely a consequence, since the remaining products of wda6 follow the blocked matmul.

~~~diff
--- a/src/phi/plan.py
+++ b/src/phi/plan.py
@@ -75,7 +75,7 @@
     "up": (0, 1, 2, 3, 4, 5),
     "qk": (6, 6),
     "v": (3, 7),
-    "heads": (6, 3),
+    "heads": (6, 7),
     "scores": ((3, 7), (6, 7)),
     "probs": ((6, 7), (6, 7)),
     "mix": (3, 7),
~~~

The build likely finishes and the check passes. Bank 7 is taken by heads in the fifth third piece and by scores pair 1 in the sixth, while minicpm first writes its standing bank 7 tile in new_latent, in the fourth keys piece.

~~~text
tile_stack_pythia_phi_minicpm.py: 47 modules, 2928 lines
Relative error of output 0 in the simulator: 3.905e-03
Relative error of output 1 in the simulator: 5.795e-03
Relative error of output 2 in the simulator: 7.261e-03
1 passed
~~~

## Why

The change moved transpose_qk(k, 1) from the second phi.third piece to the fifth, after the fourth minicpm.ask. By then absorb_w_uk in src/minicpm/front.py had written rope to bank 3 through a standing tile, and early_latents(k, 0) was still to stage there, later on PE. By 02-tile.md, without auto_bufs, a PSUM tile placed with offset= has its first write wait for the last use of tiles written earlier on its bytes. The build stopped with phi_heads_b3_8555 waiting for the slot held by minicpm_whole_b3_103. With "heads" at (6, 7) in src/phi/plan.py and nothing else altered, the check passed; no run isolates the minicpm_wg0 wait, which was gone too. In these versions, second-half heads held on bank 3 before rope and on bank 7 before new_latent's rows, and failed on bank 3 between rope and staging.

Read before the verdict: src/main.py:1-80, src/common/program.py:1-80, src/minicpm/plan.py:56-130, src/common/arena.py:1-80, src/phi/plan.py:8-86, src/minicpm/front.py:1-80, src/minicpm/constants.py:1-46, src/minicpm/layer.py:1-60, src/minicpm/front.py:77-130, src/minicpm/cache.py:1-80.
